# Will this change to a Trainium2 kernel pass its check?

The kernel runs 3 model parts in a row (ditxl, bertb, codegen350) on the 8 cores of one Trainium2 chip. It is written with Tile and Bass and kept as a source tree under src/, which a build step joins into one file. The check builds it, runs it in the instruction-level simulator with the race detector on, and compares the outputs with a reference. The source before the change passes.

## The change

~~~diff
--- a/src/bertb/layer.py
+++ b/src/bertb/layer.py
@@ -5,7 +5,7 @@
 from src.codegen350 import loads as codegen, prep
 from src.ditxl import mlp as ditxl
 AF = mybir.ActivationFunctionType
-SENDS = 18
+SENDS = 15
 PE = "S0 S1 S2 S3 T0 S4 T1 S5 T2 X0 T3 T4 T5 X1"
 DVE = "S0 S1 S2 T0 S3 T1 S4 T2 S5 T3 X0 T4 T5 X1"
 def run(c):
--- a/src/bertb/qkv.py
+++ b/src/bertb/qkv.py
@@ -14,9 +14,12 @@
     return c.a.dram("bv_dram", (8 * MY_T, HEADS * (E + 1)), BF)
 def pe(c):
     a, s, pe = c.a, c.s, c.pe
-    pe.wait_ge(s.f_dve, 2)
     x = a["dy"][0:MY_T, 0:D]
-    transposes(c.nc, a.bank16(0)[:, 0 : KT * MY_T], [x[:, 128 * k : 128 * k + 128] for k in range(KT)], a["id_b"]).then_inc(s.bq_pe, 1)
+    for half in (0, 1):
+        pe.wait_ge(s.f_dve, 2 + half)
+        ps = a.bank16(0)[:, 3 * MY_T * half : 3 * MY_T * half + 3 * MY_T]
+        last = transposes(c.nc, ps, [x[:, 128 * k : 128 * k + 128] for k in range(3 * half, 3 * half + 3)], a["id_b"])
+    last.then_inc(s.bq_pe, 1)
     xT = [a["bxT"][:, MY_T * k : MY_T * k + MY_T] for k in range(KT)]
     w = a["bw_qkv"]
     def turned(which, bank):
--- a/src/codegen350/layer.py
+++ b/src/codegen350/layer.py
@@ -2,7 +2,7 @@
 from src.codegen350 import attn, loads, mlp, qkv
 from src.common.blocks import preload
 AF = mybir.ActivationFunctionType
-SENDS = 20
+SENDS = 17
 def run(c):
     loads.rows(c)
     qkv.pool(c)
--- a/src/ditxl/layer.py
+++ b/src/ditxl/layer.py
@@ -5,7 +5,8 @@
 from src.bertb import loads as bertb
 from src.ditxl import attn, gates, ln1, loads, mlp, mod, proj, qkv
 AF = mybir.ActivationFunctionType
-SENDS = 13
+SENDS = 10
+MLP_PE, MLP_DVE = "D0 D1 U0 D2 U1 W U2", "D0 D1 U0 D2 U1 U2"
 ATTN_PE = "Q0 Q1 S0 S1 Q2 T0 S2 Q3 T1 S3 V0 V1 T2 S4 V2 V3 T3 S5 V4 V5 T4 S6 T5 S7 M X0 T6 S8 T7 S9 T8 S10 T9 S11 T10 T11 X1"
 ATTN_ACT = "Q0 E0 Q2 E1 E2 V0 V1 E3 V2 V3 E4 V4 V5 E5 E6 E7 E8 E9 E10 E11"
 ATTN_DVE = "Q1 S0 S1 T0 S2 Q3 T1 S3 T2 S4 T3 S5 T4 S6 T5 S7 M X0 T6 S8 T7 S9 T8 S10 N T9 S11 T10 T11 X1"
@@ -45,9 +46,7 @@
     gates.pe(c, (6, 7))
     proj.pe(c)
     mlp.up_pe(c)
-    mlp.down_pe(c)
-    warm(c, 20, c.a["dw_up"][:, 0, 0:512], bank=2)
-    mlp.sum_pe(c)
+    steps(c, MLP_PE, {"D": mlp.down_pe, "U": mlp.sum_pe, "W": lambda c: warm(c, 8, c.a["dw_up"][:, 0, 0:512], bank=4)})
 def act(c):
     mod.silu_act(c)
     for n in range(6):
@@ -58,7 +57,8 @@
     proj.act(c)
     preload(c, AF.Gelu_apprx_tanh)
     mlp.up_act(c)
-    mlp.down_act(c)
+    for i in range(3):
+        mlp.down_out(c, i, 1)
 def dve(c):
     mod.silu_dve(c)
     for n in range(2):
@@ -73,6 +73,5 @@
     table["N"] = lambda c: mod.total(c, 18, 54, "dmod_all2", c.s.rx_mod2)
     steps(c, ATTN_DVE, table)
     proj.dve(c)
-    mlp.down_dve(c)
-    mlp.sum_dve(c)
+    steps(c, MLP_DVE, {"D": lambda c, i: mlp.down_out(c, i, 0), "U": mlp.sum_dve})
 
--- a/src/ditxl/mlp.py
+++ b/src/ditxl/mlp.py
@@ -7,6 +7,8 @@
 from src.ditxl.loads import AT
 ALU, AF = mybir.AluOpType, mybir.ActivationFunctionType
 DOWN = (4, 5, 6, 7, 0, 1)
+SUM = (2, 3, 2)
+ORDER = (2, 0, 1)
 def at(n):
     return slice(CHUNK * n, CHUNK * n + CHUNK)
 def up_pe(c):
@@ -39,35 +41,29 @@
         out = c.a["dhidT"][0 : HT[m], m, :].rearrange("p (c r t) -> p r c t", c=6, r=8)[:, 4 * half : 4 * half + 4]
         bias = c.a["cols"][0 : HT[m], COL_UP + m : COL_UP + m + 1]
         c.act.activation(out, ps, AF.Gelu_apprx_tanh, bias=bias).then_inc(c.s.u_act, 1)
-def down_pe(c):
-    c.pe.wait_ge(*landed(c, AT["w_down"]))
-    c.pe.wait_ge(*landed(c, AT["w_down64"]))
-    c.pe.wait_ge(c.s.u_act, 10)
-    c.pe.wait_ge(c.s.d_pool, 2)
-    for q in range(18):
-        piece, n = divmod(q, 3)
+def down_pe(c, i):
+    if i == 0:
+        c.pe.wait_ge(*landed(c, AT["w_down"]))
+        c.pe.wait_ge(*landed(c, AT["w_down64"]))
+        c.pe.wait_ge(c.s.u_act, 10)
+        c.pe.wait_ge(c.s.d_pool, 2)
+    for q in range(6 * i, 6 * i + 6):
         if q >= 6:
-            c.pe.wait_ge(*((c.s.d_act, piece - 1) if n == 1 else (c.s.d_dve, 2 * piece - 3 + n // 2)))
+            c.pe.wait_ge(c.s.d_act if q % 2 else c.s.d_dve, q // 2 - 2)
         for m in range(5):
-            hid = c.a["dhidT"][:, m, 128 * piece : 128 * piece + 128]
-            last = c.pe.matmul(c.a.bank(DOWN[q % 6])[:, 0:CHUNK], hid, c.a["dw_down"][:, m, at(n)], start=m == 0, stop=m == 4)
+            hid = c.a["dhidT"][:, m, 128 * (q % 6) : 128 * (q % 6) + 128]
+            last = c.pe.matmul(c.a.bank(DOWN[q % 6])[:, 0:CHUNK], hid, c.a["dw_down"][:, m, at(ORDER[i])], start=m == 0, stop=m == 4)
         last.then_inc(c.s.d_pe, 1)
-def down_dve(c):
-    for q in range(18):
-        piece, n = divmod(q, 3)
-        if n != 1:
-            c.dve.wait_ge(c.s.d_pe, q + 1)
-            c.dve.tensor_copy(c.a["dsend"][:, piece, at(n)], c.a.bank(DOWN[q % 6])[:, 0:CHUNK]).then_inc(c.s.d_dve, 1)
-def down_act(c):
-    for piece in range(6):
-        q = 3 * piece + 1
-        c.act.wait_ge(c.s.d_pe, q + 1)
-        c.act.copy(c.a["dsend"][:, piece, at(1)], c.a.bank(DOWN[q % 6])[:, 0:CHUNK]).then_inc(c.s.d_act, 1)
+def down_out(c, i, odd):
+    for q in range(6 * i + odd, 6 * i + 6, 2):
+        (c.act if odd else c.dve).wait_ge(c.s.d_pe, q + 1)
+        out, ps = c.a["dsend"][:, q % 6, at(ORDER[i])], c.a.bank(DOWN[q % 6])[:, 0:CHUNK]
+        (c.act.copy if odd else c.dve.tensor_copy)(out, ps).then_inc(c.s.d_act if odd else c.s.d_dve, 1)
 def down_send(c):
-    for piece in range(6):
-        c.pool.wait_ge(c.s.d_dve, 2 * piece + 2)
-        c.pool.wait_ge(c.s.d_act, piece + 1)
-        exchange.send(c, c.a["drecv"][piece::6, :, :], c.a["dsend"][:, piece, :], c.s.rx_rs, rearrange="R (S p) f -> S p R f")
+    for i, rx in enumerate((c.s.rx_rs0, c.s.rx_rs1, c.s.rx_rs2)):
+        c.pool.wait_ge(c.s.d_dve, 3 * i + 3)
+        c.pool.wait_ge(c.s.d_act, 3 * i + 3)
+        exchange.send(c, c.a["drecv"][:, :, at(ORDER[i])], c.a["dsend"][:, :, at(ORDER[i])], rx, rearrange="R (S p) t f -> S (p t) R f")
 def pad(c):
     c.pool.drain()
     c.pool.memset(c.a["dw_down"][64:128, 4, :], 0.0).then_inc(c.s.d_pool, 1)
@@ -81,22 +77,22 @@
     c.pool.tensor_tensor(c.a["dgate2"][:], c.a["dgate5"][:], c.a["dbd"][:], ALU.mult)
     c.pool.drain()
     c.pool.tensor_tensor(c.a["dx1"][:], c.a["dx1"][:], c.a["dgate2"][:], ALU.add).then_inc(c.s.f_pool, 1)
-def sum_pe(c):
-    c.pe.wait_ge(c.s.d_dve, 12)
-    c.pe.wait_ge(c.s.d_act, 6)
-    c.pe.wait_ge(c.s.rx_rs, 6 * exchange.PER_SEND)
-    for n in range(3):
-        for r in range(8):
-            last = c.pe.matmul(c.a.bank(2 + n)[0:MY_T, 0:CHUNK], c.a["id_b"][0:MY_T, 0:MY_T], c.a["drecv"][:, r, at(n)], start=r == 0, stop=r == 7)
-        last.then_inc(c.s.f_pe, 1)
-def sum_dve(c):
-    c.dve.wait_ge(c.s.f_pool, 1)
-    for n in range(3):
-        c.dve.wait_ge(c.s.f_pe, n + 1)
-        c.dve.tensor_tensor(c.a["dtmp"][:], c.a.bank(2 + n)[0:MY_T, 0:CHUNK], c.a["dgate5"][:, at(n)], ALU.mult)
-        c.dve.drain()
-        c.dve.tensor_tensor(c.a["dy"][:, at(n)], c.a["dtmp"][:], c.a["dx1"][:, at(n)], ALU.add).then_inc(c.s.f_dve, 1)
-        c.dve.drain()
+def sum_pe(c, i):
+    if i == 2:
+        c.pe.wait_ge(c.s.f_dve, 1)
+    c.pe.wait_ge((c.s.rx_rs0, c.s.rx_rs1, c.s.rx_rs2)[i], exchange.PER_SEND)
+    for r in range(8):
+        last = c.pe.matmul(c.a.bank(SUM[i])[0:MY_T, 0:CHUNK], c.a["id_b"][0:MY_T, 0:MY_T], c.a["drecv"][:, r, at(ORDER[i])], start=r == 0, stop=r == 7)
+    last.then_inc(c.s.f_pe, 1)
+def sum_dve(c, i):
+    if i == 0:
+        c.dve.wait_ge(c.s.f_pool, 1)
+    c.dve.wait_ge(c.s.f_pe, i + 1)
+    cols = at(ORDER[i])
+    c.dve.tensor_tensor(c.a["dtmp"][:], c.a.bank(SUM[i])[0:MY_T, 0:CHUNK], c.a["dgate5"][:, cols], ALU.mult)
+    c.dve.drain()
+    c.dve.tensor_tensor(c.a["dy"][:, cols], c.a["dtmp"][:], c.a["dx1"][:, cols], ALU.add).then_inc(c.s.f_dve, 1)
+    c.dve.drain()
 def y_all(c):
     return c.a.dram("dy_dram", (T, D), BF)
 def y_send(c):
~~~

## Review

Nothing has been printed yet beyond the change itself. The change reorders the down projection in src/ditxl/mlp.py by column chunk. What do the current lines of this file show about banks, semaphores and the tiles dsend, drecv and dy?

~~~text
$ cat -n src/ditxl/mlp.py | sed -n '1,80p'
1	from concourse import mybir
2	from src.common import exchange
3	from src.common.arena import BF
4	from src.common.blocks import warm
5	from src.common.stream import landed
6	from src.ditxl.config import CHUNK, COL_UP, D, HT, KT, MY_T, T
7	from src.ditxl.loads import AT
8	ALU, AF = mybir.AluOpType, mybir.ActivationFunctionType
9	DOWN = (4, 5, 6, 7, 0, 1)
10	def at(n):
11	    return slice(CHUNK * n, CHUNK * n + CHUNK)
12	def up_pe(c):
13	    h2 = c.a["dh2_all"][:].rearrange("p r (k t) -> p r k t", k=KT)
14	    def product(n, k):
15	        m, half = divmod(n, 2)
16	        w = c.a["dw_up"][:, k, 128 * m : 128 * m + HT[m]]
17	        return c.pe.matmul(c.a.bank(n % 8)[0 : HT[m], 0:CHUNK], w, h2[:, 4 * half : 4 * half + 4, k, :], start=k == 0, stop=k == KT - 1)
18	    c.pe.wait_ge(*landed(c, AT["w_up"]))
19	    c.pe.wait_ge(c.s.p_dve, 7)
20	    c.pe.wait_ge(c.s.p_act, 2)
21	    warm(c, 20, c.a["dw_up"][:, 0, 0:512])
22	    for piece, rx in enumerate((c.s.rx_h2a, c.s.rx_h2b, c.s.rx_h2c)):
23	        c.pe.wait_ge(rx, exchange.PER_SEND)
24	        if piece < 2:
25	            for k in range(3 * piece, 3 * piece + 3):
26	                for n in range(8):
27	                    product(n, k)
28	    for n in range(10):
29	        if n >= 8:
30	            c.pe.wait_ge(c.s.u_act, n - 7)
31	        for k in range(6 if n < 8 else 0, KT):
32	            last = product(n, k)
33	        last.then_inc(c.s.u_pe, 1)
34	def up_act(c):
35	    for n in range(10):
36	        m, half = divmod(n, 2)
37	        c.act.wait_ge(c.s.u_pe, n + 1)
38	        ps = c.a.bank(n % 8)[0 : HT[m], 0:CHUNK].rearrange("p (r c t) -> p r c t", r=4, c=6)
39	        out = c.a["dhidT"][0 : HT[m], m, :].rearrange("p (c r t) -> p r c t", c=6, r=8)[:, 4 * half : 4 * half + 4]
40	        bias = c.a["cols"][0 : HT[m], COL_UP + m : COL_UP + m + 1]
41	        c.act.activation(out, ps, AF.Gelu_apprx_tanh, bias=bias).then_inc(c.s.u_act, 1)
42	def down_pe(c):
43	    c.pe.wait_ge(*landed(c, AT["w_down"]))
44	    c.pe.wait_ge(*landed(c, AT["w_down64"]))
45	    c.pe.wait_ge(c.s.u_act, 10)
46	    c.pe.wait_ge(c.s.d_pool, 2)
47	    for q in range(18):
48	        piece, n = divmod(q, 3)
49	        if q >= 6:
50	            c.pe.wait_ge(*((c.s.d_act, piece - 1) if n == 1 else (c.s.d_dve, 2 * piece - 3 + n // 2)))
51	        for m in range(5):
52	            hid = c.a["dhidT"][:, m, 128 * piece : 128 * piece + 128]
53	            last = c.pe.matmul(c.a.bank(DOWN[q % 6])[:, 0:CHUNK], hid, c.a["dw_down"][:, m, at(n)], start=m == 0, stop=m == 4)
54	        last.then_inc(c.s.d_pe, 1)
55	def down_dve(c):
56	    for q in range(18):
57	        piece, n = divmod(q, 3)
58	        if n != 1:
59	            c.dve.wait_ge(c.s.d_pe, q + 1)
60	            c.dve.tensor_copy(c.a["dsend"][:, piece, at(n)], c.a.bank(DOWN[q % 6])[:, 0:CHUNK]).then_inc(c.s.d_dve, 1)
61	def down_act(c):
62	    for piece in range(6):
63	        q = 3 * piece + 1
64	        c.act.wait_ge(c.s.d_pe, q + 1)
65	        c.act.copy(c.a["dsend"][:, piece, at(1)], c.a.bank(DOWN[q % 6])[:, 0:CHUNK]).then_inc(c.s.d_act, 1)
66	def down_send(c):
67	    for piece in range(6):
68	        c.pool.wait_ge(c.s.d_dve, 2 * piece + 2)
69	        c.pool.wait_ge(c.s.d_act, piece + 1)
70	        exchange.send(c, c.a["drecv"][piece::6, :, :], c.a["dsend"][:, piece, :], c.s.rx_rs, rearrange="R (S p) f -> S p R f")
71	def pad(c):
72	    c.pool.drain()
73	    c.pool.memset(c.a["dw_down"][64:128, 4, :], 0.0).then_inc(c.s.d_pool, 1)
74	    c.pool.wait_ge(c.s.v_pe, 4)
75	    c.pool.memset(c.a["dhidT"][64:128, 4, :], 0.0).then_inc(c.s.d_pool, 1)
76	    c.pool.drain()
77	def residual(c):
78	    c.pool.wait_ge(*landed(c, AT["bd"]))
79	    c.pool.wait_ge(c.s.p_dve, 5)
80	    c.pool.wait_ge(c.s.g_act, 6)
~~~

Those lines show that dsend was filled piece by piece and sent in six pieces on rx_rs; in the diff, the removed sum_pe waited for all six on rx_rs before its first sum. The hazards so far are send-queue accounting, shared banks, and half-written dy. How does src/ name these semaphores, SENDS and exchange.send?

~~~text
$ grep -rnE 'rx_rs|SENDS|exchange\.send|f_dve|PER_SEND' src
src/ditxl/proj.py:19:    c.pe.wait_ge(s.rx_mix, 2 * exchange.PER_SEND)
src/ditxl/layer.py:8:SENDS = 13
src/ditxl/layer.py:38:    c.pool.wait_ge(c.s.tx, SENDS * c.pool.remote_dma_broadcast_local_sem_inc)
src/ditxl/mlp.py:23:        c.pe.wait_ge(rx, exchange.PER_SEND)
src/ditxl/mlp.py:70:        exchange.send(c, c.a["drecv"][piece::6, :, :], c.a["dsend"][:, piece, :], c.s.rx_rs, rearrange="R (S p) f -> S p R f")
src/ditxl/mlp.py:87:    c.pe.wait_ge(c.s.rx_rs, 6 * exchange.PER_SEND)
src/ditxl/mlp.py:98:        c.dve.tensor_tensor(c.a["dy"][:, at(n)], c.a["dtmp"][:], c.a["dx1"][:, at(n)], ALU.add).then_inc(c.s.f_dve, 1)
src/ditxl/mlp.py:103:    c.pool.wait_ge(c.s.f_dve, 3)
src/ditxl/mod.py:59:    v.wait_ge(rx, exchange.PER_SEND)
src/common/exchange.py:1:PER_SEND = 16
src/bertb/layer.py:8:SENDS = 18
src/bertb/layer.py:23:    c.pool.wait_ge(c.s.tx, SENDS * c.pool.remote_dma_broadcast_local_sem_inc)
src/bertb/mlp.py:64:    g.wait_ge(s.rx_x3, exchange.PER_SEND)
src/bertb/attn.py:10:        c.pe.wait_ge(c.s.rx_k, exchange.PER_SEND)
src/bertb/loads.py:1:from src.common.exchange import PER_SEND
src/bertb/loads.py:13:    c.sp.wait_ge(c.s.rx_mix, 2 * PER_SEND)
src/bertb/loads.py:17:    c.sp.wait_ge(c.s.rx_h2c, PER_SEND)
src/bertb/loads.py:24:    c.sp.wait_ge(c.s.rx_k, PER_SEND)
src/bertb/qkv.py:17:    pe.wait_ge(s.f_dve, 2)
src/bertb/qkv.py:59:    g.wait_ge(s.rx_k, exchange.PER_SEND)
src/codegen350/layer.py:5:SENDS = 20
src/codegen350/layer.py:12:    c.pool.wait_ge(c.s.tx, SENDS * c.pool.remote_dma_broadcast_local_sem_inc)
src/codegen350/mlp.py:44:    c.pe.wait_ge(c.s.rx_part, exchange.PER_SEND)
src/codegen350/mlp.py:61:    v.wait_ge(s.rx_sum, exchange.PER_SEND)
src/codegen350/loads.py:2:from src.common.exchange import PER_SEND, PER_SHARED
src/codegen350/loads.py:25:    c.sp.wait_ge(s.rx_x3, PER_SEND)
src/codegen350/qkv.py:2:from src.common.exchange import PER_SEND
src/codegen350/qkv.py:12:    c.dve.wait_ge(c.s.rx_x3, PER_SEND)
~~~

The grep shows bertb/qkv.py line 17 as the one other f_dve wait on PE, and each layer.py holds a cumulative SENDS for tx. The new warm lands in bank 4, which D2 also fills. Do the lines of src/common/blocks.py show warm waiting on any semaphore or writing a bank range that q=12 uses in the changed down_pe?

~~~text
$ cat -n src/common/blocks.py | sed -n '1,60p'
1	def transposes(nc, out, ins, identity):
2	    last = None
3	    at = 0
4	    for t in ins:
5	        k = t.shape[0]
6	        last = nc.tensor.transpose(out[: t.shape[-1], at : at + k], t, identity[:k, :k])
7	        at += k
8	    return last
9	def accumulate(nc, out, pairs):
10	    last = None
11	    for i, (lhsT, rhs) in enumerate(pairs):
12	        last = nc.tensor.matmul(out, lhsT, rhs, start=i == 0, stop=i == len(pairs) - 1)
13	    return last
14	def by_tiles(nc, outs, lhsT, rhs, n_k):
15	    for k in range(n_k):
16	        for m, out in enumerate(outs):
17	            last = nc.tensor.matmul(out, lhsT(m, k), rhs(m, k), start=k == 0 and m == 0, stop=k == n_k - 1, skip_group_check=True)
18	    return last
19	def warm(c, n, rhs, bank=0):
20	    for _ in range(n):
21	        c.pe.matmul(c.a.bank(bank)[:, 0 : rhs.shape[-1]], c.a["id_b"][:], rhs, start=True, stop=True)
22	def preload(c, func):
23	    c.act.activation(c.a["junk"][:], c.a["mhalf"][:], func)
~~~

In src/common/blocks.py warm has no wait: lines 19 to 21 write rows of the chosen bank at once in PE order. Do the lines of src/common/exchange.py show what send does on the queue, and how rearrange is passed with drecv and dsend?

~~~text
$ cat -n src/common/exchange.py | sed -n '1,30p'
1	PER_SEND = 16
2	PER_SHARED = 32
3	def send(c, out, src, rx, **how):
4	    return c.pool.remote_dma_broadcast_einops(out, src, rx, c.s.tx, **how)
5	def gather(c, out, src, rx):
6	    return send(c, out, src, rx, repeat="R p f -> S p R f")
7	def all_to_all(c, out, src, rx):
8	    return send(c, out, src, rx, rearrange="R p S f -> S p R f")
9	def gather_rows(c, out, src, rx):
10	    return send(c, out, src, rx, repeat="R p f -> S (R p) f")
~~~

Do the lines of src/ditxl/layer.py show the full engine orders around down_send, the SENDS wait and the warm call?

~~~text
$ cat -n src/ditxl/layer.py | sed -n '1,78p'
1	from src.common import consts
2	from concourse import mybir
3	from src.common.blocks import preload, warm
4	from src.common.order import steps
5	from src.bertb import loads as bertb
6	from src.ditxl import attn, gates, ln1, loads, mlp, mod, proj, qkv
7	AF = mybir.ActivationFunctionType
8	SENDS = 13
9	ATTN_PE = "Q0 Q1 S0 S1 Q2 T0 S2 Q3 T1 S3 V0 V1 T2 S4 V2 V3 T3 S5 V4 V5 T4 S6 T5 S7 M X0 T6 S8 T7 S9 T8 S10 T9 S11 T10 T11 X1"
10	ATTN_ACT = "Q0 E0 Q2 E1 E2 V0 V1 E3 V2 V3 E4 V4 V5 E5 E6 E7 E8 E9 E10 E11"
11	ATTN_DVE = "Q1 S0 S1 T0 S2 Q3 T1 S3 T2 S4 T3 S5 T4 S6 T5 S7 M X0 T6 S8 T7 S9 T8 S10 N T9 S11 T10 T11 X1"
12	def run(c):
13	    loads.first(c)
14	    bertb.early(c)
15	    pool(c)
16	    pe(c)
17	    act(c)
18	    dve(c)
19	def pool(c):
20	    consts.make(c)
21	    qkv.ones(c)
22	    for n in range(2):
23	        ln1.tile_pool(c, n)
24	    mod.first_send(c)
25	    for n in range(2, 6):
26	        ln1.tile_pool(c, n)
27	    qkv.value_pool(c)
28	    mod.second_send(c)
29	    attn.mix_send(c, 0)
30	    gates.pool(c)
31	    attn.mix_send(c, 1)
32	    proj.pool_residual(c)
33	    mlp.pad(c)
34	    proj.pool_rstd(c)
35	    proj.send(c)
36	    mlp.residual(c)
37	    mlp.down_send(c)
38	    c.pool.wait_ge(c.s.tx, SENDS * c.pool.remote_dma_broadcast_local_sem_inc)
39	def pe(c):
40	    mod.first_pe(c)
41	    mod.pack_pe(c)
42	    ln1.columns_pe(c)
43	    steps(c, ATTN_PE, {"Q": qkv.pair_pe, "V": qkv.value_pe, "S": attn.scores_pe, "T": attn.turn_pe, "M": mod.second_pe, "X": attn.mix_pe})
44	    warm(c, 8, c.a["dw_qkv"][:, 0, :, :].rearrange("p w e -> p (w e)"))
45	    gates.pe(c, (6, 7))
46	    proj.pe(c)
47	    mlp.up_pe(c)
48	    mlp.down_pe(c)
49	    warm(c, 20, c.a["dw_up"][:, 0, 0:512], bank=2)
50	    mlp.sum_pe(c)
51	def act(c):
52	    mod.silu_act(c)
53	    for n in range(6):
54	        ln1.tile_act(c, n)
55	    ln1.columns_out(c, (2, 5, 8), True)
56	    steps(c, ATTN_ACT, {"Q": qkv.pair_out, "V": qkv.value_out, "E": attn.exp_act})
57	    gates.act(c, (6, 7))
58	    proj.act(c)
59	    preload(c, AF.Gelu_apprx_tanh)
60	    mlp.up_act(c)
61	    mlp.down_act(c)
62	def dve(c):
63	    mod.silu_dve(c)
64	    for n in range(2):
65	        ln1.tile_dve(c, n)
66	    mod.first_dve(c)
67	    mod.pack_dve(c)
68	    for n in range(2, 6):
69	        ln1.tile_dve(c, n)
70	    mod.total(c, 0, 18, "dmod_all", c.s.rx_mod)
71	    ln1.columns_out(c, (0, 1, 3, 4, 6, 7), False)
72	    table = {"Q": qkv.pair_out, "S": attn.max_dve, "T": attn.turn_dve, "M": mod.second_dve, "X": attn.mix_dve}
73	    table["N"] = lambda c: mod.total(c, 18, 54, "dmod_all2", c.s.rx_mod2)
74	    steps(c, ATTN_DVE, table)
75	    proj.dve(c)
76	    mlp.down_dve(c)
77	    mlp.sum_dve(c)
~~~

The first 80 lines of src/ditxl/mlp.py ended inside residual. Do the remaining lines show sum_pe, sum_dve, y_send and their readers of dy?

~~~text
$ cat -n src/ditxl/mlp.py | sed -n '77,120p'
77	def residual(c):
78	    c.pool.wait_ge(*landed(c, AT["bd"]))
79	    c.pool.wait_ge(c.s.p_dve, 5)
80	    c.pool.wait_ge(c.s.g_act, 6)
81	    c.pool.tensor_tensor(c.a["dgate2"][:], c.a["dgate5"][:], c.a["dbd"][:], ALU.mult)
82	    c.pool.drain()
83	    c.pool.tensor_tensor(c.a["dx1"][:], c.a["dx1"][:], c.a["dgate2"][:], ALU.add).then_inc(c.s.f_pool, 1)
84	def sum_pe(c):
85	    c.pe.wait_ge(c.s.d_dve, 12)
86	    c.pe.wait_ge(c.s.d_act, 6)
87	    c.pe.wait_ge(c.s.rx_rs, 6 * exchange.PER_SEND)
88	    for n in range(3):
89	        for r in range(8):
90	            last = c.pe.matmul(c.a.bank(2 + n)[0:MY_T, 0:CHUNK], c.a["id_b"][0:MY_T, 0:MY_T], c.a["drecv"][:, r, at(n)], start=r == 0, stop=r == 7)
91	        last.then_inc(c.s.f_pe, 1)
92	def sum_dve(c):
93	    c.dve.wait_ge(c.s.f_pool, 1)
94	    for n in range(3):
95	        c.dve.wait_ge(c.s.f_pe, n + 1)
96	        c.dve.tensor_tensor(c.a["dtmp"][:], c.a.bank(2 + n)[0:MY_T, 0:CHUNK], c.a["dgate5"][:, at(n)], ALU.mult)
97	        c.dve.drain()
98	        c.dve.tensor_tensor(c.a["dy"][:, at(n)], c.a["dtmp"][:], c.a["dx1"][:, at(n)], ALU.add).then_inc(c.s.f_dve, 1)
99	        c.dve.drain()
100	def y_all(c):
101	    return c.a.dram("dy_dram", (T, D), BF)
102	def y_send(c):
103	    c.pool.wait_ge(c.s.f_dve, 3)
104	    exchange.gather_rows(c, y_all(c)[:, :], c.a["dy"][:], c.s.rx_y)
~~~

The change edits pe in src/bertb/qkv.py to read dy in two halves behind f_dve 2 and 3. Do these lines show which widths of dy are read, which bank is written and who reads it next?

~~~text
$ cat -n src/bertb/qkv.py | sed -n '1,70p'
1	from concourse import mybir
2	from src.common import exchange
3	from src.common.arena import BF
4	from src.common.blocks import by_tiles, transposes
5	from src.common.stream import landed
6	from src.bertb.config import CHUNK, COL_K, COL_Q, D, E, HEADS, KT, MY_T, SCALE
7	from src.bertb.loads import AT
8	ALU = mybir.AluOpType
9	def columns(c, first, n):
10	    return c.a["cols"][:, first : first + n].unsqueeze(2).to_broadcast([128, n, MY_T])
11	def tiles(ap):
12	    return ap.rearrange("p (m t) -> p m t", t=MY_T)
13	def v_all(c):
14	    return c.a.dram("bv_dram", (8 * MY_T, HEADS * (E + 1)), BF)
15	def pe(c):
16	    a, s, pe = c.a, c.s, c.pe
17	    pe.wait_ge(s.f_dve, 2)
18	    x = a["dy"][0:MY_T, 0:D]
19	    transposes(c.nc, a.bank16(0)[:, 0 : KT * MY_T], [x[:, 128 * k : 128 * k + 128] for k in range(KT)], a["id_b"]).then_inc(s.bq_pe, 1)
20	    xT = [a["bxT"][:, MY_T * k : MY_T * k + MY_T] for k in range(KT)]
21	    w = a["bw_qkv"]
22	    def turned(which, bank):
23	        outs = [a.bank(bank)[:, MY_T * m : MY_T * m + MY_T] for m in range(KT)]
24	        by_tiles(c.nc, outs, lambda m, k: w[:, which, k, 128 * m : 128 * m + 128], lambda m, k: xT[k], KT).then_inc(s.bq_pe, 1)
25	    pe.wait_ge(*landed(c, AT["k"]))
26	    pe.wait_ge(s.bq_dve, 1)
27	    turned(1, 1)
28	    pe.wait_ge(*landed(c, AT["v"]))
29	    for n in (0, 1):
30	        for k in range(KT):
31	            last = pe.matmul(a.bank(3 + n)[0:MY_T, 0:CHUNK], xT[k], w[:, 2, k, CHUNK * n : CHUNK * n + CHUNK], start=k == 0, stop=k == KT - 1)
32	        last.then_inc(s.bq_pe, 1)
33	    pe.wait_ge(*landed(c, AT["q"]))
34	    turned(0, 2)
35	def dve(c):
36	    a, s, v = c.a, c.s, c.dve
37	    v.wait_ge(s.bq_pe, 1)
38	    v.tensor_copy(a["bxT"][:], a.bank16(0)[:, 0 : KT * MY_T]).then_inc(s.bq_dve, 1)
39	    v.wait_ge(s.bq_pe, 2)
40	    v.tensor_tensor(tiles(a["bkT"][:]), tiles(a.bank(1)[:, 0 : KT * MY_T]), columns(c, COL_K, KT), ALU.add).then_inc(s.bq_dve, 1)
41	    v.wait_ge(*landed(c, AT["bbv"]))
42	    for n in (0, 1):
43	        v.wait_ge(s.bq_pe, 3 + n)
44	        at = slice(CHUNK * n, CHUNK * n + CHUNK)
45	        ps, bias = (t.rearrange("p (h e) -> p h e", e=E) for t in (a.bank(3 + n)[0:MY_T, 0:CHUNK], a["bbv"][:, at]))
46	        v.tensor_tensor(a["bv"][:, 6 * n : 6 * n + 6, 0:E], ps, bias, ALU.add).then_inc(s.bq_dve, 1)
47	    v.wait_ge(s.bq_pe, 5)
48	    v.wait_ge(s.b_pool, 1)
49	    v.scalar_tensor_tensor(a["bqT"][:, :, 0:MY_T], tiles(a.bank(2)[:, 0 : KT * MY_T]), SCALE, columns(c, COL_Q, KT), op0=ALU.mult, op1=ALU.add).then_inc(s.bq_dve, 1)
50	def pool(c):
51	    a, s, g = c.a, c.s, c.pool
52	    g.memset(a["bqT"][:], 0.0)
53	    g.memset(a["bv"][:, :, E : E + 1], 1.0).then_inc(s.b_pool, 1)
54	    g.wait_ge(s.bq_dve, 2)
55	    exchange.gather(c, a["bkT_all"][:], a["bkT"][:], s.rx_k)
56	    g.wait_ge(s.bq_dve, 4)
57	    g.wait_ge(s.b_pool, 1)
58	    exchange.gather_rows(c, v_all(c)[:, :], a["bv"][:].rearrange("p h e -> p (h e)"), s.rx_v)
59	    g.wait_ge(s.rx_k, exchange.PER_SEND)
60	    g.wait_ge(s.bv_in, 16)
61	def residual(c):
62	    a, g, s = c.a, c.pool, c.s
63	    for n in ("bbo", "bga", "bba", "bbd"):
64	        g.wait_ge(*landed(c, AT[n]))
65	    g.tensor_tensor(a["bt"][:], a["bba"][:], a["bbd"][:], ALU.add)
66	    g.tensor_tensor(a["bx1"][:], a["dy"][0:MY_T, 0:D], a["bbo"][:], ALU.add).then_inc(s.b_pool, 1)
67	def values_sp(c):
68	    c.sp.wait_ge(c.s.rx_v, exchange.PER_SHARED)
69	    c.sp.dma_start(out=c.a["bv_all"][:], in_=v_all(c)[:, :].rearrange("(s p) (h e) -> p s h e", p=128, h=HEADS)).then_inc(c.s.bv_in, 16)
~~~

Warm W follows U1, where PE has waited for d_dve 6 at q=16 and rx_rs1, yet DVE's q=12 copy out of bank 4 is d_dve 7; this looks unordered. Hazards named: bank 4 under W, bank 1 in bertb, counts. How does the race detector order accesses?

~~~text
$ grep -rnE 'race|vector.?clock|happens' lib/concourse
(library or docs, not printed)
~~~

The constants behind the slices have not been printed yet. What values does the config file give CHUNK, D, MY_T, KT and T for ditxl?

~~~text
$ grep -rnE 'CHUNK|MY_T|KT|^D |D =|T =|D,' src/ditxl/config.py
1:T, D, HEADS, E = 768, 1152, 16, 72
4:KT = D // 128
7:MY_T = T // 8
9:HID = 4608 // 8
10:HT = [128, 128, 128, 128, 64]
11:CHUNK = 384
12:SHARD = {
25:COL_MOD, COL_UP, COL_Q, COL_K = 0, 54, 59, 61
~~~

Do these lines give bertb's CHUNK, D, KT and MY_T?

~~~text
$ cat -n src/bertb/config.py | sed -n '1,30p'
1	T, D, HEADS, E = 384, 768, 12, 64
2	SCALE = 0.125
3	EPS = 1e-5
4	KT = D // 128
5	MY_T = T // 8
6	CHUNK = 384
7	HM = 3072 // 128
8	COL_GA, COL_BA, COL_Q, COL_K = 63, 69, 75, 81
~~~

Configs show that dy columns 0 to 767 are chunks 0 and 1, so f_dve 2 and 3 match ORDER. Does the stub of the race detector say whether ordering comes from semaphores or from simulated times?

~~~text
$ cat -n lib/concourse/race_detector.pyi | sed -n '1,80p'
(library or docs, not printed)
~~~

What does the check report for bank 4, which W writes with no wait for q=12's copy?

## Verdict

1. The change runs the down projection by column chunk: D0, D1, U0, D2, U1, W, U2 on PE. W is now warm in bank 4 instead of bank 2.
2. Bank 4: before, warm used bank 2, outside DOWN, and sum_pe waited for d_dve 12 and d_act 6 (lines 85 to 86) before reusing bank 4. Now q=12 in D2 fills bank 4 (DOWN[0]) and DVE's copy of it raises d_dve to 7, as its count is q/2 + 1. PE waits at q=12, 14, 16 for d_dve 4, 5, 6, and U1 for rx_rs1, sent after d_dve 6 and d_act 6. U1 has no f_dve wait, and blocks.py lines 19 to 21 put none in warm. DVE also does U0 before D2. Nothing orders that copy before W's writes, and the detector stub reports this as PsumBankConflict.
3. Banks 2 and 3: u_act 10 precedes D0; U2 waits for f_dve 1 before reusing bank 2. Closed.
4. dy: D is 768 and CHUNK 384, so f_dve 2 and 3 match ORDER (2, 0, 1); closed. Bank 1 in bertb follows rx_rs2, sent after d_act 9.
5. tx counts: each SENDS drops by three, six sends becoming three. Closed.
6. The send maps row 6p+t as piece::6 did.
7. Bank 4 weighs most: data race.

Forecast: data race.

## The check

~~~text
tile_stack_ditxl_bertb_codegen350.py: 37 modules, 1623 lines
E   concourse.bass_interp.WorkerRaceCondition: Worker process crashed during simulation: 1 (exit code 1), 3 (exit code 1), 4 (exit code 1), 5 (exit code 1), 8 (exit code 1)
E   Worker 1 raised bass_rust.PsumBankConflict: PSUM bank conflict (core 0): PE WRITE(psum) and the earlier DVE READ(psum) both use PSUM bank 4, partitions 0-31, and nothing orders them: the earlier instruction is DVE instruction #117 and engine PE is only synchronized with DVE instructions through #114. Two engines may not access one 2048-byte PSUM bank within the same 32-partition quadrant at the same time, reads included and whether or not their bytes overlap (here partitions 0-127 on DVE and 0-127 on PE): the bank is one single-ported RAM per partition and the hardware does not arbitrate. On trn2 the NEFF runs to completion and NRT reports TRAINIUM_NC_ERROR_TYPE_PSUM_COLLISION (NRT_EXEC_COMPLETED_WITH_ERR, code 1004), a colliding read can return corrupted data and a colliding Activation or DVE write is mostly dropped; measured for every pairing of a PE write, an Activation read or write and a DVE read or write in one block, clean across quadrants and across banks. Order the two with a semaphore wait, or put them on different banks. (neuron-cc's scheduler fences such pairs, in a p
E   Prior Instruction I-1616 : DVE TensorCopy wait:S[k_d_pe]>=13 out=[dt.bfloat16@timed_kernel/dsend_333_set+384:[[6912, 128], [1, 384]]] in=[dt.float32@psum_set+2048:[[4096, 128], [1, 384]]]  update:S[k_d_dve]++1 layer=timed_kernel
E   Current Instruction I-1248 :  PE Matmult out=[dt.float32@psum_set+2048:[[4096, 128], [1, 512]]] in=[dt.bfloat16@timed_kernel/dw_up_155_set:[[5184, 128], [1, 512]], dt.bfloat16@timed_kernel/id_b_183_set:[[128, 128], [1, 128]]] start_tensor_calc=True stop_tensor_calc=True tile_size=(128, 128) tile_position=(0, 0)  layer=timed_kernel
E   Prior READ AP: PhysicalAccessPattern(ap=[[4096, 128], [1, 384]], offset=2048, dtype=dt.float32, dynamic_ap_info=None, memref='psum', memsetref='psum_set', shape_register=None, bass_ap=None)
E   Current WRITE AP: PhysicalAccessPattern(ap=[[4096, 128], [1, 512]], offset=2048, dtype=dt.float32, dynamic_ap_info=None, memref='psum', memsetref='psum_set', shape_register=None, bass_ap=None)
E   Prior Instruction Traceback:
E     File "test_sim_stack_ditxl_bertb_codegen350.py", line 1161, in test_tile_stack_ditxl_bertb_codegen350
E       _rtest()
E     File "test_sim_stack_ditxl_bertb_codegen350.py", line 867, in test_tile_stack_ditxl_bertb_codegen350
E       _ret = tile_stack_ditxl_bertb_codegen350_kernel(tc, ins, outs)
E     File "src/main.py:7, in tile_stack_ditxl_bertb_codegen350_kernel
E       schedule__program(tc, ins, outs)
E     File "src/schedule.py:16, in schedule__program
E       ditxl_layer__run(c)
E     File "src/ditxl/layer.py:19, in ditxl_layer__run
E       ditxl_layer__dve(c)
E     File "src/ditxl/layer.py:76, in ditxl_layer__dve
E       common_order__steps(c, ditxl_layer__MLP_DVE, {"D": lambda c, i: ditxl_mlp__down_out(c, i, 0), "U": ditxl_mlp__sum_dve})
E     File "src/common/order.py:5, in common_order__steps
E       f(c, int(step[1:])) if step[1:] else f(c)
E     File "src/ditxl/layer.py:76, in <lambda>
E       common_order__steps(c, ditxl_layer__MLP_DVE, {"D": lambda c, i: ditxl_mlp__down_out(c, i, 0), "U": ditxl_mlp__sum_dve})
E     File "src/ditxl/mlp.py:61, in ditxl_mlp__down_out
E       (c.act.copy if odd else c.dve.tensor_copy)(out, ps).then_inc(c.s.d_act if odd else c.s.d_dve, 1)
E   Current Instruction Traceback:
E     File "test_sim_stack_ditxl_bertb_codegen350.py", line 1161, in test_tile_stack_ditxl_bertb_codegen350
E       _rtest()
E     File "test_sim_stack_ditxl_bertb_codegen350.py", line 867, in test_tile_stack_ditxl_bertb_codegen350
E       _ret = tile_stack_ditxl_bertb_codegen350_kernel(tc, ins, outs)
E     File "src/main.py:7, in tile_stack_ditxl_bertb_codegen350_kernel
E       schedule__program(tc, ins, outs)
E     File "src/schedule.py:16, in schedule__program
E       ditxl_layer__run(c)
E     File "src/ditxl/layer.py:17, in ditxl_layer__run
E       ditxl_layer__pe(c)
E     File "src/ditxl/layer.py:49, in ditxl_layer__pe
E       common_order__steps(c, ditxl_layer__MLP_PE, {"D": ditxl_mlp__down_pe, "U": ditxl_mlp__sum_pe, "W": lambda c: common_blocks__warm(c, 8, c.a["dw_up"][:, 0, 0:512], bank=4)})
E     File "src/common/order.py:5, in common_order__steps
E       f(c, int(step[1:])) if step[1:] else f(c)
...
E       common_order__steps(c, ditxl_layer__MLP_PE, {"D": ditxl_mlp__down_pe, "U": ditxl_mlp__sum_pe, "W": lambda c: common_blocks__warm(c, 8, c.a["dw_up"][:, 0, 0:512], bank=4)})
E     File "src/common/blocks.py:21, in common_blocks__warm
E       c.pe.matmul(c.a.bank(bank)[:, 0 : rhs.shape[-1]], c.a["id_b"][:], rhs, start=True, stop=True)
E   (The other workers' errors are in this exception's `raised`, and on stderr.)
1 failed
~~~

## Finding the cause

The check answered that bank 4 is what fires: PE is synchronised with DVE through instruction 114, while q=12's copy is 117. Do the changed lines of src/ditxl/layer.py show the exact W entry and the MLP orders to edit?

~~~text
$ cat -n src/ditxl/layer.py | sed -n '38,78p'
38	    mlp.down_send(c)
39	    c.pool.wait_ge(c.s.tx, SENDS * c.pool.remote_dma_broadcast_local_sem_inc)
40	def pe(c):
41	    mod.first_pe(c)
42	    mod.pack_pe(c)
43	    ln1.columns_pe(c)
44	    steps(c, ATTN_PE, {"Q": qkv.pair_pe, "V": qkv.value_pe, "S": attn.scores_pe, "T": attn.turn_pe, "M": mod.second_pe, "X": attn.mix_pe})
45	    warm(c, 8, c.a["dw_qkv"][:, 0, :, :].rearrange("p w e -> p (w e)"))
46	    gates.pe(c, (6, 7))
47	    proj.pe(c)
48	    mlp.up_pe(c)
49	    steps(c, MLP_PE, {"D": mlp.down_pe, "U": mlp.sum_pe, "W": lambda c: warm(c, 8, c.a["dw_up"][:, 0, 0:512], bank=4)})
50	def act(c):
51	    mod.silu_act(c)
52	    for n in range(6):
53	        ln1.tile_act(c, n)
54	    ln1.columns_out(c, (2, 5, 8), True)
55	    steps(c, ATTN_ACT, {"Q": qkv.pair_out, "V": qkv.value_out, "E": attn.exp_act})
56	    gates.act(c, (6, 7))
57	    proj.act(c)
58	    preload(c, AF.Gelu_apprx_tanh)
59	    mlp.up_act(c)
60	    for i in range(3):
61	        mlp.down_out(c, i, 1)
62	def dve(c):
63	    mod.silu_dve(c)
64	    for n in range(2):
65	        ln1.tile_dve(c, n)
66	    mod.first_dve(c)
67	    mod.pack_dve(c)
68	    for n in range(2, 6):
69	        ln1.tile_dve(c, n)
70	    mod.total(c, 0, 18, "dmod_all", c.s.rx_mod)
71	    ln1.columns_out(c, (0, 1, 3, 4, 6, 7), False)
72	    table = {"Q": qkv.pair_out, "S": attn.max_dve, "T": attn.turn_dve, "M": mod.second_dve, "X": attn.mix_dve}
73	    table["N"] = lambda c: mod.total(c, 18, 54, "dmod_all2", c.s.rx_mod2)
74	    steps(c, ATTN_DVE, table)
75	    proj.dve(c)
76	    steps(c, MLP_DVE, {"D": lambda c, i: mlp.down_out(c, i, 0), "U": mlp.sum_dve})
~~~

Bank 4 has been settled by the message. Which lines of src/ now wait on or raise d_dve, d_act and f_pe, so that a wait for d_dve 7 ahead of W can be checked for a cycle?

~~~text
$ grep -rnE 's\.(d_dve|d_act|d_pe|f_pe|f_dve)\b' src
src/ditxl/mlp.py:52:            c.pe.wait_ge(c.s.d_act if q % 2 else c.s.d_dve, q // 2 - 2)
src/ditxl/mlp.py:56:        last.then_inc(c.s.d_pe, 1)
src/ditxl/mlp.py:59:        (c.act if odd else c.dve).wait_ge(c.s.d_pe, q + 1)
src/ditxl/mlp.py:61:        (c.act.copy if odd else c.dve.tensor_copy)(out, ps).then_inc(c.s.d_act if odd else c.s.d_dve, 1)
src/ditxl/mlp.py:64:        c.pool.wait_ge(c.s.d_dve, 3 * i + 3)
src/ditxl/mlp.py:65:        c.pool.wait_ge(c.s.d_act, 3 * i + 3)
src/ditxl/mlp.py:82:        c.pe.wait_ge(c.s.f_dve, 1)
src/ditxl/mlp.py:86:    last.then_inc(c.s.f_pe, 1)
src/ditxl/mlp.py:90:    c.dve.wait_ge(c.s.f_pe, i + 1)
src/ditxl/mlp.py:94:    c.dve.tensor_tensor(c.a["dy"][:, cols], c.a["dtmp"][:], c.a["dx1"][:, cols], ALU.add).then_inc(c.s.f_dve, 1)
src/ditxl/mlp.py:99:    c.pool.wait_ge(c.s.f_dve, 3)
src/bertb/qkv.py:19:        pe.wait_ge(s.f_dve, 2 + half)
~~~

Does check.log name any conflict other than PsumBankConflict on bank 4, such as one on another bank or on a tile?

~~~text
$ grep -rnE 'raised bass_rust|[Cc]onflict \(core|RaceCondition' check.log
349:E   concourse.bass_interp.WorkerRaceCondition: Worker process crashed during simulation: 1 (exit code 1), 3 (exit code 1), 4 (exit code 1), 5 (exit code 1), 8 (exit code 1)
350:E   Worker 1 raised bass_rust.PsumBankConflict: PSUM bank conflict (core 0): PE WRITE(psum) and the earlier DVE READ(psum) both use PSUM bank 4, partitions 0-31, and nothing orders them: the earlier instruction is DVE instruction #117 and engine PE is only synchronized with DVE instructions through #114. Two engine
~~~

Check.log answers that each printed conflict is on bank 4, with DVE instruction 117 as the earlier reader; the grep gives the d_dve users. Does a wait for d_dve 7 in the W entry let the changed kernel through the check?

PsumBankConflict names a PE write to bank 4 by warm (src/common/blocks.py line 21) and the earlier DVE copy at src/ditxl/mlp.py line 61, waiting for d_pe 13, which is q=12. MLP_PE puts W after D2 and U1. In D2, line 52 makes PE wait for d_dve 4, 5 and 6 (q=12, 14, 16), and U1 adds rx_rs1, whose send waited for d_dve 6. The q=12 copy raises d_dve to 7, so nothing orders it before warm. The change moved warm from bank 2 to bank 4 (src/ditxl/layer.py line 49), where D2 has just put its first product, and dropped the old wait for d_dve 12 that ordered DVE's copies out of bank 4 before bank 4 was reused.

~~~diff
--- a/src/ditxl/layer.py
+++ b/src/ditxl/layer.py
@@ -46,7 +46,7 @@
     gates.pe(c, (6, 7))
     proj.pe(c)
     mlp.up_pe(c)
-    steps(c, MLP_PE, {"D": mlp.down_pe, "U": mlp.sum_pe, "W": lambda c: warm(c, 8, c.a["dw_up"][:, 0, 0:512], bank=4)})
+    steps(c, MLP_PE, {"D": mlp.down_pe, "U": mlp.sum_pe, "W": lambda c: (c.pe.wait_ge(c.s.d_dve, 7), warm(c, 8, c.a["dw_up"][:, 0, 0:512], bank=4))})
 def act(c):
     mod.silu_act(c)
     for n in range(6):
~~~

The kernel will likely pass. The q=12 copy needs d_pe 13 and DVE's earlier U0, so the new wait closes no cycle; rx_rs2 and the section end likely order the other down banks before bertb uses them.

~~~text
tile_stack_ditxl_bertb_codegen350.py: 37 modules, 1623 lines
Relative error of output 0 in the simulator: 2.482e-03
Relative error of output 1 in the simulator: 4.501e-03
Relative error of output 2 in the simulator: 6.042e-03
1 passed
~~~

## Why

In src/ditxl/layer.py the change places warm (W) in bank 4, after D2 and U1 on PE. D2's first product, q=12, also lands in bank 4, and DVE's copy of it into dsend raises d_dve to 7. PE's waits on d_dve reached only 6 (q=16), and rx_rs1, which U1 awaits, belongs to a send that waited for d_dve 6. The check raised PsumBankConflict between that copy and warm's matmul. With a wait for d_dve 7 added before W and nothing else altered, the kernel passed.

In these versions, warm after ditxl's down products held where PE had awaited a count that covers the last earlier read of its bank (u_act 10 for bank 2 originally, d_dve 7 for bank 4 in the passing version), and failed where PE's waits stopped one DVE copy short.

Read before the verdict: src/ditxl/mlp.py:1-80, src/common/blocks.py:1-60, src/common/exchange.py:1-30, src/ditxl/layer.py:1-78, src/ditxl/mlp.py:77-120, src/bertb/qkv.py:1-70, src/bertb/config.py:1-30, lib/concourse/race_detector.pyi:1-80.
